# Will this change to a Trainium2 kernel pass its check?

The kernel runs 3 model parts in a row (gemma270, modernb, openelm) on the 8 cores of one Trainium2 chip. It is written with Tile and Bass and kept as a source tree under src/, which a build step joins into one file. The check builds it, runs it in the instruction-level simulator with the race detector on, and compares the outputs with a reference. The source before the change passes.

## The change

~~~diff
--- a/src/common/stream.py
+++ b/src/common/stream.py
@@ -1,8 +1,15 @@
 from src.common.arena import BF16
-RING = 12
+RING, PIECE, WINDOW = 32, 5 * 1024, 3
+class Load:
+    def __init__(self, tensor, dst, src, span):
+        self.tensor, self.dst, self.src, self.span = tensor, dst, src, span
+    def pieces(self):
+        count = self.dst.shape[1]
+        step = max(1, PIECE * count // (self.span.stop - self.span.start))
+        return [slice(i, min(i + step, count)) for i in range(0, count, step)]
 class Stream:
     def __init__(self, k):
-        self.k, self.shelf, self.loads, self.sent, self.live = k, k.arena.shelf["ring"], [], 0, {}
+        self.k, self.shelf, self.loads, self.sent, self.piece, self.live = k, k.arena.shelf["ring"], [], 0, 0, {}
         self.sems = [k.tc.alloc_semaphore(f"stream{i}") for i in range(RING)]
     def plan(self, name, shape, src, rows=None, view=None):
         size = 2
@@ -12,24 +19,38 @@
             self.shelf.reopen()
         first = self.shelf.at
         tensor = self.shelf.put(name, shape, BF16)
-        self.loads.append((tensor, view(tensor[:]) if view else tensor[:rows], src, range(first, self.shelf.at)))
+        self.loads.append(Load(tensor, view(tensor[:]) if view else tensor[:rows], src, range(first, self.shelf.at)))
         return tensor
-    def send(self, most=None):
-        k = self.k
-        while self.sent < len(self.loads) and most != 0:
-            tensor, dst, src, span = self.loads[self.sent]
-            if any(span.start < other.stop and other.start < span.stop for other in self.live.values()):
+    def ready(self, most):
+        out = []
+        for load in self.loads[self.sent : self.sent + (most or len(self.loads))]:
+            if any(load.span.start < other.stop and other.start < load.span.stop for other in self.live.values()):
                 break
-            sem = self.sems[self.sent % RING]
-            with k.tc.tile_critical(name=f"stream{self.sent}", done={(sem, 16): [tensor[:]]}):
-                k.nc.sync.dma_start(dst, src).then_inc(sem, 16)
-            self.live[tensor.name] = span
-            self.sent += 1
-            most = most and most - 1
-    def free(self, *tensors):
+            self.live[load.tensor.name] = load.span
+            out.append(load)
+        return out
+    def send(self, most=None, behind=()):
+        nc, loads, table, under_way = self.k.nc, self.ready(most), {}, []
+        if not loads:
+            return
+        with self.k.tc.tile_critical(name=f"stream{self.sent}", done=table):
+            if behind:
+                nc.sync.keepalive_nop([nc.sync.lower_ap(t[:]) for t in behind])
+            for load in loads:
+                for piece in load.pieces():
+                    if len(under_way) >= WINDOW:
+                        nc.sync.wait_ge(*under_way[-WINDOW])
+                    sem = self.sems[self.piece % RING]
+                    under_way.append((sem, 16 * sum(sem is other for other, _ in under_way) + 16))
+                    nc.sync.dma_start(load.dst[:, piece], load.src[:, piece]).then_inc(sem, 16)
+                    table[under_way[-1]] = [load.tensor[:]]
+                    self.piece += 1
+                self.sent += 1
+            table[under_way[-1]].extend(t[:] for t in behind)
+    def free(self, *tensors, behind=()):
         for tensor in tensors:
             del self.live[tensor.name]
-        self.send()
+        self.send(behind=behind)
 def packed(matrix, rows=128):
     return matrix.rearrange("(p c) n -> p c n", p=rows)
 def blocks(matrix, rows=128):
--- a/src/gemma/config.py
+++ b/src/gemma/config.py
@@ -3,12 +3,12 @@
 HT = 16
 EPS = 1e-6
 class Group:
-    def __init__(self, name, first, count):
+    def __init__(self, name, first, count, turns):
         self.name, self.first, self.n = name, first, count
+        self.turns = turns
         self.tiles = range(first // 32, (first + count) // 32)
         self.keys = range(first // 16, (first + count) // 16)
-        self.half = HT // 4
-A, B = Group("a", 0, 64), Group("b", 64, 96)
+A, B = Group("a", 0, 64, 2), Group("b", 64, 96, 4)
 GROUPS = (A, B)
 OWNER = [g for g in GROUPS for _ in g.keys]
 ENTER = {A: (0, 1, 2), B: (3, 4, 5)}
@@ -19,8 +19,8 @@
 TURN = (4, 5)
 MIX = 6
 OUT = {A: (7, 6), B: (7, 6)}
-GATE = {A: (0, 1, 2, 3), B: (4, 5, 2, 3)}
-DOWN = {A: (0, 1), B: (6, 7)}
+GATE = {A: ((0, 2), (1, 3)), B: ((4, 5), (0, 2), (1, 3), (4, 5))}
+DOWN = {A: (6, 7), B: (0, 1)}
 def runs(b):
     tiles = list(range(2 * b + 2))
     return [tiles[i : i + 4] for i in range(0, len(tiles), 4)]
--- a/src/gemma/gate.py
+++ b/src/gemma/gate.py
@@ -4,26 +4,18 @@
 from src.gemma.config import CH, GATE, HT
 ACT = mybir.ActivationFunctionType
 ALU = mybir.AluOpType
-def project(k, l, t, w):
-    nc, n = k.nc, t.n
-    banks = [k.arena.bank[i] for i in GATE[t.g]]
-    with Section(k, f"g{l}_gate_{t.g.name}") as s:
-        made = []
-        for i in range(HT // 4):
-            gel, own = t.gel[i % 2], banks[2 * (i % 2) : 2 * (i % 2) + 2]
-            if i > 1:
-                s.wait(nc.tensor, made[i - 2])
-            for bank, wt in zip(own, (w.gate, w.up)):
-                for j in range(4):
-                    for ch in range(CH):
-                        mm = nc.tensor.matmul(wide(bank, [4, n])[:, j, :], wt[:, ch, 4 * i + j :: HT], t.h[:, ch, :], start=ch == 0, stop=ch == CH - 1)
-                if wt is w.gate:
-                    s.wait(nc.scalar, s.pe(mm))
-            upped = s.pe(mm)
-            if i > 1:
-                s.wait(nc.scalar, made[i - 2])
-            gelled = s.act(nc.scalar.activation(gel[:], wide(own[0], [4, n]), ACT.Gelu_apprx_tanh))
-            s.wait(nc.vector, upped, gelled)
-            made.append(s.dve(nc.vector.tensor_tensor(t.hid[:, 4 * i : 4 * i + 4, :], gel[:], wide(own[1], [4, n]), ALU.mult)))
-        s.ends(pe=[w.gate, w.up, t.h, *banks], act=[banks[0], banks[2], *t.gel], dve=[banks[1], banks[3], *t.gel, t.hid])
+def project(k, l, t, w, i):
+    nc, n, gel, tiles = k.nc, t.n, t.gel[i % 2], HT // t.g.turns
+    bg, bu = (k.arena.bank[j] for j in GATE[t.g][i])
+    with Section(k, f"g{l}_gate_{t.g.name}{i}") as s:
+        for bank, wt in ((bg, w.gate), (bu, w.up)):
+            for j in range(tiles):
+                for ch in range(CH):
+                    mm = nc.tensor.matmul(wide(bank, [tiles, n])[:, j, :], wt[:, ch, tiles * i + j :: HT], t.h[:, ch, :], start=ch == 0, stop=ch == CH - 1)
+            if wt is w.gate:
+                s.wait(nc.scalar, s.pe(mm))
+        gelled = s.act(nc.scalar.activation(gel[:], wide(bg, [tiles, n]), ACT.Gelu_apprx_tanh))
+        s.wait(nc.vector, s.pe(mm), gelled)
+        s.dve(nc.vector.tensor_tensor(t.hid[:, tiles * i : tiles * i + tiles, :], gel[:], wide(bu, [tiles, n]), ALU.mult))
+        s.ends(pe=[w.gate, w.up, t.h, bg, bu], act=[bg, gel], dve=[bu, gel, t.hid])
 
--- a/src/gemma/plan.py
+++ b/src/gemma/plan.py
@@ -31,7 +31,7 @@
         self.qt = work("g_qt" + s, [P, HALVES, HEADS, n])
         self.qu = work("g_qu" + s, [P, HALVES, HEADS, n])
         end, k.arena.shelf["work"].at = k.arena.shelf["work"].at, back
-        self.gel = [work(f"g_gel{i}" + s, [P, 4, n]) for i in range(2)]
+        self.gel = [work(f"g_gel{i}" + s, [P, HT // g.turns, n]) for i in range(2)]
         self.hid = work("g_hid" + s, [P, HT, n])
         assert k.arena.shelf["work"].at <= end
         k.arena.shelf["work"].at = end
--- a/src/gemma/query.py
+++ b/src/gemma/query.py
@@ -19,20 +19,18 @@
             s.wait(nc.scalar, asked)
             gained = s.act(nc.scalar.activation(t.qg[:, e], pq, ACT.Copy, scale=pl.qnorm.cols[:, e, l : l + 1]))
             s.act(nc.scalar.activation(t.qsq[:, e].rearrange("p b h a -> p h b a"), pq.rearrange("p h (b a) -> p h b a", a=32), ACT.Square))
-            s.wait(nc.gpsimd, gained)
-            cosed = s.pool(nc.gpsimd.tensor_tensor(t.qt[:, e], t.qg[:, e], t.cos[:].unsqueeze(1).broadcast_to([128, HEADS, n]), ALU.mult))
-        s.wait(nc.vector, gained)
+            s.wait(nc.vector, gained)
+            s.dve(nc.vector.tensor_tensor(t.qt[:, e], t.qg[:, e], t.cos[:].unsqueeze(1).broadcast_to([128, HEADS, n]), ALU.mult))
         for e in range(HALVES):
             turned = s.dve(nc.vector.tensor_tensor(t.qu[:, e], t.qg[:, 1 - e], t.sin[:, e, :].unsqueeze(1).broadcast_to([128, HEADS, n]), ALU.mult))
-        s.wait(nc.vector, turned, cosed)
+        s.wait(nc.vector, turned)
         for e in range(HALVES):
             split = [a[:, e].rearrange("p h (b a) -> p h b a", a=32) for a in (t.qt, t.qu)]
             s.dve(nc.vector.tensor_tensor(t.q[:, e].rearrange("p b h a -> p h b a"), *split, ALU.add))
         s.ends(
             pe=[w.q, t.h, *banks],
             act=[*banks, t.qg, t.qsq, pl.qnorm.cols],
-            pool=[t.qg, t.cos, t.qt],
-            dve=[t.qg, t.sin, t.qt, t.qu, t.q],
+            dve=[t.qg, t.cos, t.sin, t.qt, t.qu, t.q],
         )
 def roots(k, l, t):
     nc, c, n, bank = k.nc, k.c, t.n, k.arena.bank[ROWS[t.g]]
--- a/src/schedule.py
+++ b/src/schedule.py
@@ -1,3 +1,4 @@
+from functools import partial
 from src.common import consts, exchange, gains, matrices
 from src.common.arena import BF16, Arena
 from src.common.order import Lanes
@@ -31,11 +32,10 @@
     pid = nc.sync.partition_id()
     for g in GROUPS:
         load.rows(k, pl.tok[g], pid)
-    k.stream.send(2)
+    k.stream.send(3)
     load.small(k, pid)
     for g in GROUPS:
         load.turns(k, pl.tok[g], pid)
-    k.stream.send()
     consts.build(k)
     nc.scalar.preload_act_table_set("natural_log_exp_and_others")
     for g in GROUPS:
@@ -51,7 +51,6 @@
 def gemma(k, l):
     nc, pl, w = k.nc, k.g, k.gw[l]
     a, b = (pl.tok[g] for g in GROUPS)
-    last = l == 1
     for t in (a, b):
         kv.project(k, l, t, w)
         exchange.gather(
@@ -60,29 +59,34 @@
             (pl.vals[t.g][:], t.vs[:], "R (c p) f -> S (R p) c f", {"p": 16}),
         )
         query.project(k, l, t, w)
+    for t in (a, b):
         query.roots(k, l, t)
-    k.stream.free(w.k, w.v, w.q)
-    for t in (a, b):
-        for i in t.g.tiles:
-            attn.score(k, l, t, i)
-            attn.turn(k, l, t, i)
-            attn.mix(k, l, t, i)
-    for t in (a, b):
-        proj.out(k, l, t, w)
-        norm.post(k, f"g{l}_out", t, OUT[t.g], pl.norm[2 + l])
-        norm.pre(k, f"g{l}_out", t, OUT[t.g][1], pl.norm[4 + l])
+    k.stream.free(w.k, w.v, w.q, behind=[pl.keys[B], pl.vals[B]])
+    score, turn, mix = ({i: partial(f, k, l, t, i) for t in (a, b) for i in t.g.tiles} for f in (attn.score, attn.turn, attn.mix))
+    score[0](), score[1](), turn[0](), score[2](), mix[0](), turn[1](), mix[1]()
+    proj.out(k, l, a, w)
+    score[3](), turn[2]()
+    norm.post(k, f"g{l}_out", a, OUT[A], pl.norm[2 + l])
+    mix[2](), score[4](), turn[3]()
+    norm.pre(k, f"g{l}_out", a, OUT[A][0], pl.norm[4 + l])
+    mix[3](), turn[4](), mix[4]()
+    proj.out(k, l, b, w)
     k.stream.free(w.o)
+    norm.post(k, f"g{l}_out", b, OUT[B], pl.norm[2 + l])
+    norm.pre(k, f"g{l}_out", b, OUT[B][1], pl.norm[4 + l])
     nc.scalar.preload_act_table_set("gelu_apprx_tanh_and_others")
     for t in (a, b):
-        gate.project(k, l, t, w)
+        for i in range(t.g.turns):
+            gate.project(k, l, t, w, i)
     k.stream.free(w.gate, w.up)
     nc.scalar.preload_act_table_set("natural_log_exp_and_others")
     for t in (a, b):
         proj.down(k, l, t, w)
+    k.stream.free(w.down)
+    for t in (a, b):
         norm.post(k, f"g{l}_down", t, DOWN[t.g], pl.norm[6 + l])
-        if not last:
+        if l == 0:
             norm.pre(k, f"g{l}_down", t, DOWN[t.g][1], pl.norm[1])
-    k.stream.free(w.down)
 def modernb(k):
     nc, pl, w = k.nc, k.m, k.mw
     a, b = (k.g.tok[g] for g in GROUPS)
~~~

## Review

The diff changes the stream's semaphores, its piecewise loads, bank numbers in config.py, and the order of steps in schedule.py. Where in src/ are stream, GATE, DOWN, OUT, half and the banks used?

~~~text
$ grep -rnE 'stream|GATE|DOWN|OUT\b|\.half|RING|bank\[|MIX|TURN\b|SCORE|ROWS' src
src/modernb/norm.py:9:    x, stat, flat, h, bank = pl.own if n == OWN else pl.halo, pl.stat[n], pl.flat[n], pl.h[n], k.arena.bank[NORM[n]]
src/modernb/norm.py:27:    nc, pl, bank = k.nc, k.m, k.arena.bank[RESIDUAL]
src/modernb/config.py:13:SCORE, TURN = (7, 0, 1), (2, 3, 4)
src/modernb/config.py:14:MIX, OUT, MEAN, SUMS = 5, 6, 7, 0
src/modernb/config.py:15:GATE = (1, 2, 3, 4)
src/modernb/config.py:16:DOWN, ROWS = 5, 6
src/modernb/mlp.py:4:from src.modernb.config import CH, DOWN, GATE, HT, OWN, ROWS
src/modernb/mlp.py:9:    banks = [k.arena.bank[i] for i in GATE]
src/modernb/mlp.py:33:    by, br = (k.arena.bank[i] for i in (DOWN, ROWS))
src/modernb/attn.py:4:from src.modernb.config import ALL, HALO, MIX, OWN, PAIRS, RUNS, SCORE, TURN
src/modernb/attn.py:10:    banks = [k.arena.bank[i] for i in SCORE]
src/modernb/attn.py:26:    banks = [k.arena.bank[i] for i in TURN]
src/modernb/attn.py:42:    nc, pl, bank = k.nc, k.m, k.arena.bank[MIX]
src/modernb/plan.py:3:from src.common.stream import blocks, packed
src/modernb/plan.py:43:            return k.stream.plan("m_w" + name, [P, rows // P, cols], split(k.ins["modernb_w_" + name][:, :]))
src/modernb/enter.py:33:    banks = [k.arena.bank[i] for i in banks]
src/modernb/enter.py:53:    nc, pl, bank = k.nc, k.m, k.arena.bank[bank]
src/modernb/qkv.py:9:    raw, rot = ([k.arena.bank[i] for i in banks] for banks in (KEYS, TURNED))
src/modernb/qkv.py:33:    raw, rot = (k.arena.bank[i] for i in QUERY)
src/modernb/qkv.py:53:    banks = [k.arena.bank[i] for n in (HALO, OWN) for i in VALS[n]]
src/modernb/qkv.py:57:                pv = wide(k.arena.bank[VALS[n][i]], [384])[:n]
src/modernb/out.py:5:from src.modernb.config import CH, D, EPS, MEAN, OUT, OWN, PAIRS, SUMS
src/modernb/out.py:9:    by, bm, bs = (k.arena.bank[i] for i in (OUT, MEAN, SUMS))
src/schedule.py:4:from src.common.stream import Stream
src/schedule.py:6:from src.gemma.config import A, B, D, DOWN, ENTER, GROUPS, OUT
src/schedule.py:14:        self.stream = Stream(self)
src/schedule.py:34:    k.stream.send(2)
src/schedule.py:38:    k.stream.send()
src/schedule.py:43:    gains.turn(k, pl.norm, k.arena.bank[6])
src/schedule.py:48:    gains.turn(k, pl.knorm, k.arena.bank[6])
src/schedule.py:49:    gains.turn(k, pl.qnorm, k.arena.bank[7])
src/schedule.py:64:    k.stream.free(w.k, w.v, w.q)
src/schedule.py:72:        norm.post(k, f"g{l}_out", t, OUT[t.g], pl.norm[2 + l])
src/schedule.py:73:        norm.pre(k, f"g{l}_out", t, OUT[t.g][1], pl.norm[4 + l])
src/schedule.py:74:    k.stream.free(w.o)
src/schedule.py:78:    k.stream.free(w.gate, w.up)
src/schedule.py:82:        norm.post(k, f"g{l}_down", t, DOWN[t.g], pl.norm[6 + l])
src/schedule.py:84:            norm.pre(k, f"g{l}_down", t, DOWN[t.g][1], pl.norm[1])
src/schedule.py:85:    k.stream.free(w.down)
src/schedule.py:95:    gains.turn(k, pl.norm, k.arena.bank[4])
(124 lines in all)
~~~

The grep listed uses in schedule.py and the modernb files, cut at 40 of 124 lines, so the gemma uses remain open. What is the old order in schedule.py, with the entry, and where do sends stand relative to small loads?

~~~text
$ cat -n src/schedule.py | sed -n '1,80p'
1	from src.common import consts, exchange, gains, matrices
2	from src.common.arena import BF16, Arena
3	from src.common.order import Lanes
4	from src.common.stream import Stream
5	from src.gemma import attn, gate, kv, load, norm, plan, proj, query, rows
6	from src.gemma.config import A, B, D, DOWN, ENTER, GROUPS, OUT
7	from src.modernb import attn as m_attn, enter, mlp as m_mlp, norm as m_norm, out as m_out, plan as m_plan, qkv as m_qkv
8	from src.modernb.config import HALO, OWN
9	from src.openelm import attn as e_attn, cache, mlp as e_mlp, out as e_out, plan as e_plan, qkv as e_qkv
10	class Kernel:
11	    def __init__(self, tc, ins, outs):
12	        self.tc, self.nc, self.ins, self.outs = tc, tc.nc, ins, outs
13	        self.arena, self.lanes = Arena(tc.nc), Lanes(tc)
14	        self.stream = Stream(self)
15	        self.c, self.sq = consts.Consts(self), matrices.Matrices(self)
16	        self.turn64 = self.sq.turn
17	        self.g = plan.Plan(self)
18	        self.gw = [plan.Weights(self, l) for l in range(2)]
19	        self.m, self.mw = m_plan.Plan(self), m_plan.Weights(self)
20	        self.e, self.ew = e_plan.Plan(self), e_plan.Weights(self)
21	def run(tc, ins, outs):
22	    with tc.manual_schedule():
23	        k = Kernel(tc, ins, outs)
24	        start(k)
25	        for l in range(2):
26	            gemma(k, l)
27	        modernb(k)
28	        openelm(k)
29	def start(k):
30	    nc, pl = k.nc, k.g
31	    pid = nc.sync.partition_id()
32	    for g in GROUPS:
33	        load.rows(k, pl.tok[g], pid)
34	    k.stream.send(2)
35	    load.small(k, pid)
36	    for g in GROUPS:
37	        load.turns(k, pl.tok[g], pid)
38	    k.stream.send()
39	    consts.build(k)
40	    nc.scalar.preload_act_table_set("natural_log_exp_and_others")
41	    for g in GROUPS:
42	        load.enter(k, pl.tok[g])
43	    gains.turn(k, pl.norm, k.arena.bank[6])
44	    for g in GROUPS:
45	        norm.pre(k, "g0", pl.tok[g], ENTER[g][2], pl.norm[0])
46	    for g in GROUPS:
47	        load.angles(k, pl.tok[g])
48	    gains.turn(k, pl.knorm, k.arena.bank[6])
49	    gains.turn(k, pl.qnorm, k.arena.bank[7])
50	    load.mask(k)
51	def gemma(k, l):
52	    nc, pl, w = k.nc, k.g, k.gw[l]
53	    a, b = (pl.tok[g] for g in GROUPS)
54	    last = l == 1
55	    for t in (a, b):
56	        kv.project(k, l, t, w)
57	        exchange.gather(
58	            k.tc,
59	            (pl.keys[t.g][:].rearrange("p r e n -> p r (e n)"), t.ks[:].rearrange("p e n -> p (e n)"), "R p f -> S p R f", {}),
60	            (pl.vals[t.g][:], t.vs[:], "R (c p) f -> S (R p) c f", {"p": 16}),
61	        )
62	        query.project(k, l, t, w)
63	        query.roots(k, l, t)
64	    k.stream.free(w.k, w.v, w.q)
65	    for t in (a, b):
66	        for i in t.g.tiles:
67	            attn.score(k, l, t, i)
68	            attn.turn(k, l, t, i)
69	            attn.mix(k, l, t, i)
70	    for t in (a, b):
71	        proj.out(k, l, t, w)
72	        norm.post(k, f"g{l}_out", t, OUT[t.g], pl.norm[2 + l])
73	        norm.pre(k, f"g{l}_out", t, OUT[t.g][1], pl.norm[4 + l])
74	    k.stream.free(w.o)
75	    nc.scalar.preload_act_table_set("gelu_apprx_tanh_and_others")
76	    for t in (a, b):
77	        gate.project(k, l, t, w)
78	    k.stream.free(w.gate, w.up)
79	    nc.scalar.preload_act_table_set("natural_log_exp_and_others")
80	    for t in (a, b):
~~~

The same grep result leaves the stream's own body unread. How does the old stream.py place tensors in the ring shelf, count its semaphores and test overlap in plan and send?

~~~text
$ cat -n src/common/stream.py | sed -n '1,50p'
1	from src.common.arena import BF16
2	RING = 12
3	class Stream:
4	    def __init__(self, k):
5	        self.k, self.shelf, self.loads, self.sent, self.live = k, k.arena.shelf["ring"], [], 0, {}
6	        self.sems = [k.tc.alloc_semaphore(f"stream{i}") for i in range(RING)]
7	    def plan(self, name, shape, src, rows=None, view=None):
8	        size = 2
9	        for n in shape[1:]:
10	            size *= n
11	        if self.shelf.at + size > self.shelf.end:
12	            self.shelf.reopen()
13	        first = self.shelf.at
14	        tensor = self.shelf.put(name, shape, BF16)
15	        self.loads.append((tensor, view(tensor[:]) if view else tensor[:rows], src, range(first, self.shelf.at)))
16	        return tensor
17	    def send(self, most=None):
18	        k = self.k
19	        while self.sent < len(self.loads) and most != 0:
20	            tensor, dst, src, span = self.loads[self.sent]
21	            if any(span.start < other.stop and other.start < span.stop for other in self.live.values()):
22	                break
23	            sem = self.sems[self.sent % RING]
24	            with k.tc.tile_critical(name=f"stream{self.sent}", done={(sem, 16): [tensor[:]]}):
25	                k.nc.sync.dma_start(dst, src).then_inc(sem, 16)
26	            self.live[tensor.name] = span
27	            self.sent += 1
28	            most = most and most - 1
29	    def free(self, *tensors):
30	        for tensor in tensors:
31	            del self.live[tensor.name]
32	        self.send()
33	def packed(matrix, rows=128):
34	    return matrix.rearrange("(p c) n -> p c n", p=rows)
35	def blocks(matrix, rows=128):
36	    return matrix.rearrange("(c p) n -> p c n", p=rows)
37	def couples(matrix, rows=128):
38	    return matrix.rearrange("(c p e) n -> p c e n", p=rows, e=2)
~~~

The reads show the old stream giving each load its own critical and one of 12 semaphores in turn, value 16. The new one can use several semaphores and window waits in one critical, with values counted per semaphore from 16 up. Which files implement tile_critical's done and keepalive_nop?

~~~text
$ grep -rnE 'done=|done:|def tile_critical|keepalive_nop|def alloc_semaphore|manual_schedule|\bdone\b' lib/concourse
(library or docs, not printed)
~~~

The schedule read shows Lanes taken from common/order.py, and gate and query sections rely on it. How does that file count the engine semaphores and turn ends into completion and ordering?

~~~text
$ cat -n src/common/order.py | sed -n '1,60p'
1	LANES = ("pe", "act", "dve", "pool", "load")
2	SETS = 8
3	class Lanes:
4	    def __init__(self, tc):
5	        self.sets = [{lane: tc.alloc_semaphore(f"s{i}_{lane}") for lane in LANES} for i in range(SETS)]
6	        self.turn = 0
7	    def next(self):
8	        self.turn += 1
9	        return self.sets[self.turn % SETS]
10	class Section:
11	    def __init__(self, k, name):
12	        self.k, self.name = k, name
13	        self.count, self.seen, self.table = dict.fromkeys(LANES, 0), {}, {}
14	    def __enter__(self):
15	        self.sems = self.k.lanes.next()
16	        self.guard = self.k.tc.tile_critical(name=self.name, done=self.table)
17	        self.guard.__enter__()
18	        return self
19	    def __exit__(self, *error):
20	        return self.guard.__exit__(*error)
21	    def mark(self, lane, inst, by=1):
22	        inst.then_inc(self.sems[lane], by)
23	        self.count[lane] += by
24	        return lane, self.count[lane]
25	    def pe(self, inst):
26	        return self.mark("pe", inst)
27	    def act(self, inst):
28	        return self.mark("act", inst)
29	    def dve(self, inst):
30	        return self.mark("dve", inst)
31	    def pool(self, inst):
32	        return self.mark("pool", inst)
33	    def load(self, inst):
34	        return self.mark("load", inst, 16)
35	    def wait(self, engine, *points):
36	        for lane, n in points:
37	            if self.seen.get((id(engine), lane), 0) < n:
38	                self.seen[id(engine), lane] = n
39	                engine.wait_ge(self.sems[lane], n)
40	    def done(self, point, *tensors):
41	        lane, n = point
42	        self.table.setdefault((self.sems[lane], n), []).extend(t[:] for t in tensors)
43	    def ends(self, **lanes):
44	        for lane in LANES:
45	            if self.count[lane]:
46	                self.done((lane, self.count[lane]), *lanes.pop(lane, ()))
47	        assert not lanes, f"{self.name}: no marks on {list(lanes)}"
~~~

The diff shows that attention steps are now interleaved between groups and with proj.out and norms. Which tiles and banks do score, turn and mix in gemma/attn.py use for each i?

~~~text
$ cat -n src/gemma/attn.py | sed -n '1,75p'
1	from concourse import mybir
2	from src.common.arena import wide
3	from src.common.order import Section
4	from src.gemma.config import HALVES, HEADS, MIX, OWNER, SCORE, TURN, runs
5	ACT = mybir.ActivationFunctionType
6	ALU = mybir.AluOpType
7	AX = mybir.AxisListType
8	def score(k, l, t, b):
9	    nc, pl, c, own = k.nc, k.g, k.c, b - t.g.tiles[0]
10	    keys, p, stat = pl.keys, pl.p[b % 2], pl.stat[b % 2]
11	    banks = [k.arena.bank[i] for i in SCORE[b]]
12	    rq, top, floor = t.rq[:, own : own + 1], stat[:, 3:4], stat[:, 4:5]
13	    with Section(k, f"g{l}_score{b}") as s:
14	        for i, run in enumerate(runs(b)):
15	            g, out, last = OWNER[run[0]], wide(banks[i], [128 * len(run)]), run[-1] == 2 * b + 1
16	            lo = 16 * (run[0] - g.keys[0])
17	            for e in range(HALVES):
18	                kk = keys[g][:, :, e, lo : lo + 16 * len(run)].rearrange("p r (c a) -> p c r a", a=16)
19	                mm = nc.tensor.matmul(out, t.q[:, e, own].rearrange("p h a -> p (h a)"), kk, start=e == 0, stop=e == 1)
20	                if last and e == 0:
21	                    nc.tensor.matmul(out[:, 128 * len(run) - 256 :], c.ident(), pl.causal[:], start=False, stop=False)
22	            scored = s.pe(mm)
23	            s.wait(nc.vector, scored)
24	            topped = s.dve(nc.vector.tensor_reduce(stat[:, i : i + 1], out, AX.X, ALU.max))
25	        s.wait(nc.vector, topped)
26	        if len(banks) > 1:
27	            topped = s.dve(nc.vector.tensor_reduce(top, stat[:, : len(banks)], AX.X, ALU.max))
28	            s.wait(nc.vector, topped)
29	        floored = s.dve(nc.vector.scalar_tensor_tensor(floor, top if len(banks) > 1 else stat[:, 0:1], -1.0, rq, ALU.mult, ALU.mult))
30	        s.wait(nc.scalar, floored)
31	        for i, run in enumerate(runs(b)):
32	            out = wide(banks[i], [128 * len(run)])
33	            s.act(nc.scalar.activation(p[:, 128 * run[0] : 128 * run[-1] + 128], out, ACT.Exp, bias=floor, scale=rq, accum_out=stat[:, 5 + i : 6 + i]))
34	        seen = [keys[g] for g in dict.fromkeys(OWNER[run[0]] for run in runs(b))]
35	        s.ends(pe=[t.q, *seen, c.eye, pl.causal, *banks], dve=[*banks, stat, t.rq], act=[*banks, p, stat, t.rq])
36	def turn(k, l, t, b):
37	    nc, pl, c = k.nc, k.g, k.c
38	    p, pt, diag, stat = (a[b % 2] for a in (pl.p, pl.pt, pl.diag, pl.stat))
39	    banks = [k.arena.bank[i] for i in TURN]
40	    with Section(k, f"g{l}_turn{b}") as s:
41	        n = len(runs(b))
42	        total, inv = stat[:, 8:9], stat[:, 9:10]
43	        if n > 1:
44	            s.wait(nc.vector, s.dve(nc.vector.tensor_reduce(total, stat[:, 5 : 5 + n], AX.X, ALU.add)))
45	        s.wait(nc.vector, s.dve(nc.vector.reciprocal(inv, total if n > 1 else stat[:, 5:6])))
46	        s.wait(nc.tensor, s.dve(nc.vector.tensor_scalar(diag[:], c.ident(), inv, None, ALU.mult)))
47	        copied = []
48	        for i, run in enumerate(runs(b)):
49	            out = wide(banks[i % 2], [len(run), 128])
50	            if i > 1:
51	                s.wait(nc.tensor, copied[i - 2])
52	            for j, kt in enumerate(run):
53	                mm = nc.tensor.matmul(out[:, j, :], p[:, 128 * kt : 128 * kt + 128], diag[:], start=True, stop=True)
54	            turned = s.pe(mm)
55	            dst = pt[:, run[0] : run[-1] + 1, :]
56	            if i % 2:
57	                s.wait(nc.vector, turned)
58	                copied.append(s.dve(nc.vector.tensor_copy(dst, out)))
59	            else:
60	                s.wait(nc.scalar, turned)
61	                copied.append(s.act(nc.scalar.activation(dst, out, ACT.Copy)))
62	        s.ends(pe=[p, diag, *banks[:n]], dve=[stat, c.eye, diag, *([pt, banks[1]] if n > 1 else [])], act=[pt, banks[0]])
63	def mix(k, l, t, b):
64	    nc, pl, own = k.nc, k.g, b - t.g.tiles[0]
65	    vals, pt, bank = pl.vals, pl.pt[b % 2], k.arena.bank[MIX]
66	    with Section(k, f"g{l}_mix{b}") as s:
67	        out = wide(bank, [HALVES, HEADS, 32])
68	        for e in range(HALVES):
69	            for kt in range(2 * b + 2):
70	                v = vals[OWNER[kt]][:, kt - OWNER[kt].keys[0], e::2]
71	                mm = nc.tensor.matmul(out[:, e].rearrange("p h a -> p (h a)"), v, pt[:, kt, :], start=kt == 0, stop=kt == 2 * b + 1)
72	        s.wait(nc.vector, s.pe(mm))
73	        s.dve(nc.vector.tensor_copy(t.mix[:, :, :, 32 * own : 32 * own + 32], out))
74	        seen = [vals[g] for g in dict.fromkeys(OWNER[: 2 * b + 2])]
75	        s.ends(pe=[*seen, pt, bank], dve=[bank, t.mix])
~~~

The diff doubles gel for A, leaves its size for B and keeps an assertion on the work shelf. Where does gemma/plan.py place gel, hid, qt, qu and the other tiles, and in which order are the weights planned?

~~~text
$ cat -n src/gemma/plan.py | sed -n '1,78p'
1	from src.common.arena import F32, P
2	from src.common.gains import Gains
3	from src.common.stream import couples, packed
4	from src.gemma.config import CH, D, GROUPS, HALVES, HEADS, HT
5	class Tokens:
6	    def __init__(self, k, g):
7	        work, n, s = k.arena.shelf["work"].put, g.n, "_" + g.name
8	        self.g, self.n = g, n
9	        self.rows = work("g_rows" + s, [n, D])
10	        self.turns = work("g_turns" + s, [n, 2, P])
11	        self.x = work("g_x" + s, [P, CH, n], F32)
12	        self.sq = work("g_sq" + s, [P, CH, n])
13	        self.rs = work("g_rs" + s, [P, n], F32)
14	        self.y = work("g_y" + s, [P, CH, n], F32)
15	        self.h = work("g_h" + s, [P, CH, n])
16	        self.cos = work("g_cos" + s, [P, n])
17	        self.sin = work("g_sin" + s, [P, 2, n])
18	        self.kg = work("g_kg" + s, [P, HALVES, n])
19	        self.ksq = work("g_ksq" + s, [P, HALVES, n])
20	        self.kt = work("g_kt" + s, [P, HALVES, n], F32)
21	        self.ku = work("g_ku" + s, [P, HALVES, n], F32)
22	        self.rk = work("g_rk" + s, [P, n], F32)
23	        self.ks = work("g_ks" + s, [P, HALVES, n])
24	        self.vs = work("g_vs" + s, [n, 256])
25	        self.q = work("g_q" + s, [P, HALVES, n // 32, HEADS, 32])
26	        self.rq = work("g_rq" + s, [P, n // 32], F32)
27	        self.mix = work("g_mix" + s, [P, HALVES, HEADS, n])
28	        back = k.arena.shelf["work"].at
29	        self.qg = work("g_qg" + s, [P, HALVES, HEADS, n])
30	        self.qsq = work("g_qsq" + s, [P, HALVES, n // 32, HEADS, 32])
31	        self.qt = work("g_qt" + s, [P, HALVES, HEADS, n])
32	        self.qu = work("g_qu" + s, [P, HALVES, HEADS, n])
33	        end, k.arena.shelf["work"].at = k.arena.shelf["work"].at, back
34	        self.gel = [work(f"g_gel{i}" + s, [P, 4, n]) for i in range(2)]
35	        self.hid = work("g_hid" + s, [P, HT, n])
36	        assert k.arena.shelf["work"].at <= end
37	        k.arena.shelf["work"].at = end
38	class Plan:
39	    def __init__(self, k):
40	        work, wire, const = (k.arena.shelf[n].put for n in ("work", "wire", "const"))
41	        self.tok = {g: Tokens(k, g) for g in GROUPS}
42	        self.p = [work(f"g_p{i}", [P, 1280]) for i in range(2)]
43	        self.pt = [work(f"g_pt{i}", [P, 10, P]) for i in range(2)]
44	        self.diag = [work(f"g_diag{i}", [P, P]) for i in range(2)]
45	        self.stat = [work(f"g_stat{i}", [P, 16], F32) for i in range(2)]
46	        self.keys = {g: wire(f"g_keys_{g.name}", [P, 8, HALVES, g.n]) for g in GROUPS}
47	        self.vals = {g: wire(f"g_vals_{g.name}", [P, g.n // 16, 256]) for g in GROUPS}
48	        self.causal = const("g_causal", [P, 256])
49	        self.places = const("g_places", [P, 257], F32)
50	        self.norm = Gains(k, "g_norm", ["gemma270_g_" + n for n in ("a", "a2", "m", "m2")], D, True, 1.0, D**0.5)
51	        self.qnorm = Gains(k, "g_qnorm", ["gemma270_g_qn"], 256, False, 0.0, 16.0 * 0.0625)
52	        self.knorm = Gains(k, "g_knorm", ["gemma270_g_kn"], 256, False, 0.0, 16.0)
53	class Weights:
54	    def __init__(self, k, layer):
55	        def plan(name, rows, cols, split=packed, view=None):
56	            return k.stream.plan(f"g{layer}_{name}", [P, rows // P, cols], split(k.ins["gemma270_w_" + name][layer, :, :]), view=view)
57	        self.k, self.v, self.q = plan("k", D, 256), plan("v", D, 256), plan("q", D, 1024)
58	        self.o = plan("o", 1024, D, couples, lambda t: t.rearrange("p (h e) n -> p h e n", e=2))
59	        self.gate, self.up, self.down = plan("gate", D, 2048), plan("up", D, 2048), plan("down", 2048, D)
~~~

The grep pointed to tile_rust.pyi lines 667, 734 and 849. The gel and hid bytes fit (A 4096 of 4096, B 4608 of 6144), and attn's b%2 buffers stay paired. What rules does done set for values and reuse of semaphores?

~~~text
$ cat -n lib/concourse/tile_rust.pyi | sed -n '846,925p'
(library or docs, not printed)
~~~

Order.py counts each section from zero and reuses 8 sets. Which banks, reads and writes do norm.py, proj.py and query.py use?

~~~text
$ grep -rnE '^[A-Z, ]+ = |bank|s\.ends|pe=|act=|dve=|pool=|load=|s\.wait|broadcast_to' src/gemma
src/gemma/proj.py:5:ACT = mybir.ActivationFunctionType
src/gemma/proj.py:11:def project(k, name, t, banks, pairs, read):
src/gemma/proj.py:12:    nc, n, bank = k.nc, t.n, k.arena.bank[banks[0]]
src/gemma/proj.py:14:        y = wide(bank, [CH, n])
src/gemma/proj.py:18:        s.wait(nc.scalar, s.pe(mm))
src/gemma/proj.py:20:        s.ends(pe=[*read, bank], act=[bank, t.sq])
src/gemma/norm.py:6:ALU = mybir.AluOpType
src/gemma/norm.py:7:def post(k, name, t, banks, gain):
src/gemma/norm.py:9:    by, bs = (k.arena.bank[i] for i in banks)
src/gemma/norm.py:15:        s.wait(nc.vector, normed)
src/gemma/norm.py:17:        s.ends(pe=[t.sq, c.ones, bs], act=[bs, t.rs, c.epsilon], dve=[by, t.rs, t.y, t.x, k.g.norm.cols])
src/gemma/norm.py:18:def pre(k, name, t, bank, gain):
src/gemma/norm.py:19:    nc, n, c, bank = k.nc, t.n, k.c, k.arena.bank[bank]
src/gemma/norm.py:21:        total = wide(bank, [n])
src/gemma/norm.py:25:        s.ends(pe=[t.sq, c.ones, bank], act=[t.x, t.sq, bank, t.rs, c.epsilon], dve=[t.x, t.rs, t.h, k.g.norm.cols])
src/gemma/query.py:6:ACT = mybir.ActivationFunctionType
src/gemma/query.py:7:ALU = mybir.AluOpType
src/gemma/query.py:10:    banks = [k.arena.bank[i] for i in QUERY[t.g]]
src/gemma/query.py:13:            pq = wide(banks[e], [HEADS, n])
src/gemma/query.py:19:            s.wait(nc.scalar, asked)
src/gemma/query.py:22:            s.wait(nc.gpsimd, gained)
src/gemma/query.py:23:            cosed = s.pool(nc.gpsimd.tensor_tensor(t.qt[:, e], t.qg[:, e], t.cos[:].unsqueeze(1).broadcast_to([128, HEADS, n]), ALU.mult))
src/gemma/query.py:24:        s.wait(nc.vector, gained)
src/gemma/query.py:26:            turned = s.dve(nc.vector.tensor_tensor(t.qu[:, e], t.qg[:, 1 - e], t.sin[:, e, :].unsqueeze(1).broadcast_to([128, HEADS, n]), ALU.mult))
src/gemma/query.py:27:        s.wait(nc.vector, turned, cosed)
src/gemma/query.py:31:        s.ends(
src/gemma/query.py:32:            pe=[w.q, t.h, *banks],
src/gemma/query.py:33:            act=[*banks, t.qg, t.qsq, pl.qnorm.cols],
src/gemma/query.py:34:            pool=[t.qg, t.cos, t.qt],
src/gemma/query.py:35:            dve=[t.qg, t.sin, t.qt, t.qu, t.q],
src/gemma/query.py:38:    nc, c, n, bank = k.nc, k.c, t.n, k.arena.bank[ROWS[t.g]]
src/gemma/query.py:40:        rows = wide(bank, [n // 32])
src/gemma/query.py:45:        s.ends(pe=[t.qsq, c.ones, bank], act=[bank, t.rq, c.epsilon])
src/gemma/config.py:1:D, CH = 640, 5
src/gemma/config.py:2:HEADS, HALVES = 4, 2
src/gemma/config.py:3:HT = 16
src/gemma/config.py:4:EPS = 1e-6
src/gemma/config.py:11:A, B = Group("a", 0, 64), Group("b", 64, 96)
src/gemma/config.py:12:GROUPS = (A, B)
src/gemma/config.py:13:OWNER = [g for g in GROUPS for _ in g.keys]
(123 lines in all)
~~~

The stub did not show done's rules. proj.py line 12 picks banks[0] and norm.py line 9 picks both banks of its pair, while score[3] and turn[2] now stand between proj.out and norm.post of group A. Which banks are in SCORE, QUERY and ROWS of config.py, and is half still used?

~~~text
$ grep -rnE '^(SCORE|QUERY|ROWS|KEYS|VALS|TURN|MIX|OUT|KEY|K[A-Z]*|V[A-Z]*|R[A-Z]*|Q[A-Z]*) = |\.half|    [0-9]: \(|nc, n, half|work\.|sync\.|dma_start|HT|g\.n\b' src/gemma
src/gemma/proj.py:4:from src.gemma.config import CH, DOWN, HALVES, HEADS, HT, OUT
src/gemma/proj.py:10:    project(k, f"g{l}_down_{t.g.name}", t, DOWN[t.g], [(w.down[:, i, :], t.hid[:, i, :]) for i in range(HT)], [w.down, t.hid])
src/gemma/config.py:3:HT = 16
src/gemma/config.py:10:        self.half = HT // 4
src/gemma/config.py:15:KV = {A: (0, 1, 2), B: (5, 6, 7)}
src/gemma/config.py:16:QUERY = {A: (3, 4), B: (0, 1)}
src/gemma/config.py:17:ROWS = {A: 2, B: 7}
src/gemma/config.py:18:SCORE = {0: (0,), 1: (1,), 2: (2, 3), 3: (0, 1), 4: (2, 3, 0)}
src/gemma/config.py:19:TURN = (4, 5)
src/gemma/config.py:20:MIX = 6
src/gemma/config.py:21:OUT = {A: (7, 6), B: (7, 6)}
src/gemma/gate.py:4:from src.gemma.config import CH, GATE, HT
src/gemma/gate.py:12:        for i in range(HT // 4):
src/gemma/gate.py:19:                        mm = nc.tensor.matmul(wide(bank, [4, n])[:, j, :], wt[:, ch, 4 * i + j :: HT], t.h[:, ch, :], start=ch == 0, stop=ch == CH - 1)
src/gemma/plan.py:4:from src.gemma.config import CH, D, GROUPS, HALVES, HEADS, HT
src/gemma/plan.py:7:        work, n, s = k.arena.shelf["work"].put, g.n, "_" + g.name
src/gemma/plan.py:35:        self.hid = work("g_hid" + s, [P, HT, n])
src/gemma/plan.py:46:        self.keys = {g: wire(f"g_keys_{g.name}", [P, 8, HALVES, g.n]) for g in GROUPS}
src/gemma/plan.py:47:        self.vals = {g: wire(f"g_vals_{g.name}", [P, g.n // 16, 256]) for g in GROUPS}
src/gemma/load.py:20:        s.load(k.nc.sync.dma_start(dst[q::2, :], src[first:last, bass.ds(pid * 2 + q, 1), :]))
src/gemma/load.py:27:        s.load(nc.sync.dma_start(pl.places[:, :256], keys[0:1, :].broadcast_to([128, 256])))
src/gemma/load.py:28:        s.load(nc.sync.dma_start(pl.places[:, 256:], own[bass.ds(pid, 1), :].rearrange("o p -> p o"), allow_slow_non_contiguous=True))
~~~

config.py closes the bank hazard for bank 7: score[3] uses 0 and 1, turn 4 and 5, mix 6, while proj.out uses 7. The grep shows half set at config.py line 10 with no use in src/gemma. Which tensors, shapes, views and shelf sizes does the ring have, and where are they freed?

~~~text
$ grep -rnE 'stream\.(plan|free)|"ring"|Shelf\(|def reopen|couples\(|blocks\(|packed\(|[=,(] ?plan\("|self\.end|, D = |^D,|^D =|INNER|self\.[a-z, .]+ = .*plan\(|view=' src
src/modernb/config.py:1:D, CH = 768, 6
src/modernb/plan.py:43:            return k.stream.plan("m_w" + name, [P, rows // P, cols], split(k.ins["modernb_w_" + name][:, :]))
src/modernb/plan.py:44:        self.k, self.q, self.v = (plan(n, D, D) for n in "kqv")
src/modernb/plan.py:45:        self.o = plan("o", D, D, blocks)
src/modernb/plan.py:46:        self.gate, self.up, self.down = plan("gate", D, 1152), plan("up", D, 1152), plan("down", 1152, D)
src/schedule.py:64:    k.stream.free(w.k, w.v, w.q)
src/schedule.py:74:    k.stream.free(w.o)
src/schedule.py:78:    k.stream.free(w.gate, w.up)
src/schedule.py:85:    k.stream.free(w.down)
src/schedule.py:116:    k.stream.free(w.k, w.q, w.v)
src/schedule.py:121:    k.stream.free(w.o)
src/schedule.py:123:    k.stream.free(w.gate, w.up)
src/schedule.py:125:    k.stream.free(w.down)
src/schedule.py:136:    k.stream.free(w.kpast)
src/schedule.py:143:    k.stream.free(w.q, w.k, w.v)
src/schedule.py:147:    k.stream.free(w.vals)
src/gemma/config.py:1:D, CH = 640, 5
src/gemma/plan.py:55:        def plan(name, rows, cols, split=packed, view=None):
src/gemma/plan.py:56:            return k.stream.plan(f"g{layer}_{name}", [P, rows // P, cols], split(k.ins["gemma270_w_" + name][layer, :, :]), view=view)
src/gemma/plan.py:57:        self.k, self.v, self.q = plan("k", D, 256), plan("v", D, 256), plan("q", D, 1024)
src/gemma/plan.py:58:        self.o = plan("o", 1024, D, couples, lambda t: t.rearrange("p (h e) n -> p h e n", e=2))
src/gemma/plan.py:59:        self.gate, self.up, self.down = plan("gate", D, 2048), plan("up", D, 2048), plan("down", 2048, D)
src/common/arena.py:11:    "ring": (97 * 1024, 110 * 1024),
src/common/arena.py:17:        self.first, self.at, self.end = arena.base + first, arena.base + first, arena.base + first + size
src/common/arena.py:18:    def reopen(self):
src/common/arena.py:26:        assert self.at <= self.end, f"shelf {self.name} is full at {name}: {self.at - self.end} bytes over"
src/common/arena.py:34:        self.shelf = {name: Shelf(self, name) for name in MAP}
src/common/stream.py:5:        self.k, self.shelf, self.loads, self.sent, self.live = k, k.arena.shelf["ring"], [], 0, {}
src/common/stream.py:7:    def plan(self, name, shape, src, rows=None, view=None):
src/common/stream.py:33:def packed(matrix, rows=128):
src/common/stream.py:35:def blocks(matrix, rows=128):
src/common/stream.py:37:def couples(matrix, rows=128):
src/openelm/config.py:1:D, CH = 1536, 12
src/openelm/plan.py:50:        ins, plan = k.ins, k.stream.plan
src/openelm/plan.py:52:        self.kpast = plan("e_kpast", [P, PAIRS, KT * 64], past[0], rows=ROWS)
src/openelm/plan.py:53:        self.vals = plan("e_vals", [P, PAIRS, KT * 64], past[1], rows=ROWS)
src/openelm/plan.py:54:        self.q, self.k, self.v = (plan("e_w" + n, [P, CH, w], packed(ins["openelm_w_" + n][:, :])) for n, w in (("q", 768), ("k", 192), ("v", 192)))
src/openelm/plan.py:55:        self.o = plan("e_wo", [P, QT, D], blocks(ins["openelm_w_o"][:, :]))
src/openelm/plan.py:56:        self.gate, self.up = (plan("e_w" + n, [P, CH, HT * HP], packed(ins["openelm_w_" + n][:, :])) for n in ("gate", "up"))
src/openelm/plan.py:57:        self.down = plan("e_wdown", [HP, HT, D], packed(ins["openelm_w_down"][:, :], HP))
~~~

That leaves open how Tile treats a semaphore that appears in the done of two criticals, and what a tensor listed under several entries means. Which lines in docs/ state those rules for done?

~~~text
$ grep -rnE 'done=|`done`|done.*semaphore|semaphore.*(reuse|clear|zero|reset)|keepalive' docs
(library or docs, not printed)
~~~

The docs grep (02-tile.md line 147) says that done values count from the section's entry, that sections may share a semaphore, and that a tile under several keys needs them all. The ring holds 110 KiB (arena.py line 11). exchange.gather's body and the shape of openelm's past[0] stayed unread and open. Does the changed kernel pass the check?

## Verdict

1. Stream: each load had one semaphore and one section; now pieces use 32 semaphores and several loads share a section. Each piece is listed in the table for its tensor, and 02-tile.md line 147 makes a reader await every key and permits shared semaphores. The window wait names a piece issued earlier in the same section, so it cannot wait for a later one.
2. Semaphore reuse after 32 pieces: a gemma layer has 1+1+3+2+5+5+4 = 21 pieces in 85 KiB, against a 110 KiB ring, so piece n+32 likely follows the release of piece n's memory.
3. Sync now waits at the keepalive for keys[B] and vals[B]; both gathers stand earlier in program order. The body of exchange.gather was not read, so a block there is unlikely but open.
4. Banks: proj.out holds bank 7 across score[3] (0, 1) and turn[2] (4, 5); mix uses 6. Down uses 6 and 0 with sums in 7 and 1.
5. attn.py's b % 2 tiles: score[2] follows turn[0], score[4] follows turn[2], turn[2] follows mix[0], turn[3] follows mix[1], turn[4] follows mix[2].
6. query.py: the vector engine waits for each gained half, and the last turned wait precedes the sums.
7. gel and hid take 4096 of 4096 bytes for A and 4608 of 6144 for B.
8. The slicing of openelm's past sources on dimension 1 stays open, likely sound. The heaviest risk, item 2, likely comes out safe.

Forecast: passes.

## The check

~~~text
tile_stack_gemma270_modernb_openelm.py: 36 modules, 1565 lines
Relative error of output 0 in the simulator: 5.852e-03
Relative error of output 1 in the simulator: 6.634e-03
Relative error of output 2 in the simulator: 6.999e-03
1 passed
~~~

## What the pass rests on

The kernel passes. In stream.py each piece's semaphore point lists its tensor, so a reader awaits them all. Which lines in docs/ speak of DMA completion order?

~~~text
$ grep -rnE 'out of order|in order|same queue|FIFO|completion order|RaceCondition|race detector' docs/trainium-docs
(library or docs, not printed)
~~~

The earlier docs grep placed the done rules in 02-tile.md near lines 135 to 170, read only as single cut lines. What do the full lines say of how long Tile takes a section's accesses to last?

~~~text
$ cat -n docs/trainium-docs/programming-models/02-tile.md | sed -n '132,176p'
(library or docs, not printed)
~~~

05-dma-engines.md line 425 says that, where descriptors share both the SDMA engine and its queue, the completion of a later one guarantees that an earlier one has finished reading but not writing. By 02-tile.md line 147, the section is through with a tile only once each key that lists it has been reached. By line 157, for a semaphore listed in done=, Tile raises the body's own wait_ge by what the semaphore had counted when the section began, and it delays an increment until the earlier section has made its full count; line 174 excepts increments from other cores. The stream's increments come from this core's own DMAs. Does listing the tensor only at its last piece race?

In stream.py each piece's semaphore point lists load.tensor, so a reader waits for all pieces. The patch lists the tensor only at its last piece and keeps the other points with no tiles. The window wait before piece n covers piece n-3 and older, so the two pieces before the last stay unordered with the reader. w.q has 3 pieces (chunks 0-1, 2-3, 4), so the matmuls of query.project that read chunks 0 to 3 should race with the DMA writes of pieces 0 and 1 on the sync queue.

~~~diff
--- a/src/common/stream.py
+++ b/src/common/stream.py
@@ -43,7 +43,7 @@
                     sem = self.sems[self.piece % RING]
                     under_way.append((sem, 16 * sum(sem is other for other, _ in under_way) + 16))
                     nc.sync.dma_start(load.dst[:, piece], load.src[:, piece]).then_inc(sem, 16)
-                    table[under_way[-1]] = [load.tensor[:]]
+                    table[under_way[-1]] = [load.tensor[:]] if piece.stop == load.dst.shape[1] else []
                     self.piece += 1
                 self.sent += 1
             table[under_way[-1]].extend(t[:] for t in behind)
~~~

Data race: the race detector should report RaceCondition between a sync DMA write of an early piece of g0_q and a tensor-engine matmul that reads g0_q in query.project of layer 0.

~~~text
tile_stack_gemma270_modernb_openelm.py: 36 modules, 1565 lines
Relative error of output 0 in the simulator: 5.852e-03
Relative error of output 1 in the simulator: 6.634e-03
Relative error of output 2 in the simulator: 6.999e-03
1 passed
~~~

That patch passed, so the per-piece listing is not what this check needs; why was not shown, and the detector likely orders DMAs of one queue. In gate.py each new section lets the vector engine read bank bu after waiting for the up matmuls. Does the check report a race once that one wait is gone?

In gate.project the vector wait on s.pe(mm) orders the product's read of bank bu behind the last up matmul of the same section. By 02-tile.md line 169, ordering the instructions inside such a body is the kernel's own task, done by waits and drains. The patch keeps the mark and its count, so that later sections still wait for the matmuls, and drops the vector engine's wait. The gelled point follows only the gate matmuls, thus the tensor_tensor should read bu while the tensor engine still writes it, first in section g0_gate_a0 on bank 2.

~~~diff
--- a/src/gemma/gate.py
+++ b/src/gemma/gate.py
@@ -15,7 +15,8 @@
             if wt is w.gate:
                 s.wait(nc.scalar, s.pe(mm))
         gelled = s.act(nc.scalar.activation(gel[:], wide(bg, [tiles, n]), ACT.Gelu_apprx_tanh))
-        s.wait(nc.vector, s.pe(mm), gelled)
+        s.pe(mm)
+        s.wait(nc.vector, gelled)
         s.dve(nc.vector.tensor_tensor(t.hid[:, tiles * i : tiles * i + tiles, :], gel[:], wide(bu, [tiles, n]), ALU.mult))
         s.ends(pe=[w.gate, w.up, t.h, bg, bu], act=[bg, gel], dve=[bu, gel, t.hid])
 
~~~

Data race: the race detector should report RaceCondition between an up matmul of the tensor engine that writes bank 2 and the vector tensor_tensor that reads it in g0_gate_a0.

~~~text
tile_stack_gemma270_modernb_openelm.py: 36 modules, 1566 lines
E   concourse.bass_interp.WorkerRaceCondition: Worker process crashed during simulation: 1 (exit code 1), 2 (exit code 1), 3 (exit code 1), 4 (exit code 1), 5 (exit code 1), 6 (exit code 1), 7 (exit code 1), 8 (exit code 1)
E   Worker 1 raised bass_rust.PsumBankConflict: PSUM bank conflict (core 0): DVE READ(bank2) and the earlier PE WRITE(bank2) both use PSUM bank 2, partitions 0-31, and nothing orders them: the earlier instruction is PE instruction #449 and engine DVE is only synchronized with PE instructions through #410. Two engines may not access one 2048-byte PSUM bank within the same 32-partition quadrant at the same time, reads included and whether or not their bytes overlap (here partitions 0-127 on PE and 0-127 on DVE): the bank is one single-ported RAM per partition and the hardware does not arbitrate. On trn2 the NEFF runs to completion and NRT reports TRAINIUM_NC_ERROR_TYPE_PSUM_COLLISION (NRT_EXEC_COMPLETED_WITH_ERR, code 1004), a colliding read can return corrupted data and a colliding Activation or DVE write is mostly dropped; measured for every pairing of a PE write, an Activation read or write and a DVE read or write in one block, clean across quadrants and across banks. Order the two with a semaphore wait, or put them on different banks. (neuron-cc's scheduler fences such pairs, in a 
E   Prior Instruction I-1355 :  PE Matmult out=[dt.float32@bank2_set+448:[[512, 128], [1, 64]]] in=[dt.bfloat16@timed_kernel/g_h_a_109_set+192:[[320, 128], [1, 64]], dt.bfloat16@timed_kernel/g0_up_180_set+6151:[[10240, 128], [16, 128]]] start_tensor_calc=False stop_tensor_calc=False tile_size=(128, 128) tile_position=(0, 0)  layer=timed_kernel
E   Current Instruction I-1359 : DVE TensorTensor wait:S[s4_act]>=7 out=[dt.bfloat16@timed_kernel/g_hid_a_128_set:[[1024, 128], [1, 512]]] in=[dt.bfloat16@timed_kernel/g_gel0_a_126_set:[[512, 128], [1, 512]], dt.float32@bank2_set:[[512, 128], [1, 512]]] op=AluOpType.mult  update:S[s4_dve]++1 layer=timed_kernel
E   Prior WRITE AP: PhysicalAccessPattern(ap=[[512, 128], [1, 64]], offset=448, dtype=dt.float32, dynamic_ap_info=None, memref='bank2', memsetref='bank2_set', shape_register=None, bass_ap=None)
E   Current READ AP: PhysicalAccessPattern(ap=[[512, 128], [1, 512]], offset=0, dtype=dt.float32, dynamic_ap_info=None, memref='bank2', memsetref='bank2_set', shape_register=None, bass_ap=None)
E   Prior Instruction Traceback:
E     File "test_sim_stack_gemma270_modernb_openelm.py", line 1161, in test_tile_stack_gemma270_modernb_openelm
E       _rtest()
E     File "test_sim_stack_gemma270_modernb_openelm.py", line 867, in test_tile_stack_gemma270_modernb_openelm
E       _ret = tile_stack_gemma270_modernb_openelm_kernel(tc, ins, outs)
E     File "src/main.py:12, in tile_stack_gemma270_modernb_openelm_kernel
E       schedule__run(tc, ins, outs)
E     File "src/schedule.py:27, in schedule__run
E       schedule__gemma(k, l)
E     File "src/schedule.py:80, in schedule__gemma
E       gemma_gate__project(k, l, t, w, i)
E     File "src/gemma/gate.py:14, in gemma_gate__project
E       mm = nc.tensor.matmul(common_arena__wide(bank, [tiles, n])[:, j, :], wt[:, ch, tiles * i + j :: gemma_config__HT], t.h[:, ch, :], start=ch == 0, stop=ch == gemma_config__CH - 1)
E   Current Instruction Traceback:
E     File "test_sim_stack_gemma270_modernb_openelm.py", line 1161, in test_tile_stack_gemma270_modernb_openelm
E       _rtest()
E     File "test_sim_stack_gemma270_modernb_openelm.py", line 867, in test_tile_stack_gemma270_modernb_openelm
E       _ret = tile_stack_gemma270_modernb_openelm_kernel(tc, ins, outs)
E     File "src/main.py:12, in tile_stack_gemma270_modernb_openelm_kernel
E       schedule__run(tc, ins, outs)
E     File "src/schedule.py:27, in schedule__run
E       schedule__gemma(k, l)
E     File "src/schedule.py:80, in schedule__gemma
E       gemma_gate__project(k, l, t, w, i)
E     File "src/gemma/gate.py:20, in gemma_gate__project
E       s.dve(nc.vector.tensor_tensor(t.hid[:, tiles * i : tiles * i + tiles, :], gel[:], common_arena__wide(bu, [tiles, n]), gemma_gate__ALU.mult))
E   (The other workers' errors are in this exception's `raised`, and on stderr.)
1 failed
~~~

## Why

The changed kernel passed. In gate.py, the vector engine's tensor_tensor reads bank bu behind a wait on the mark of the last up matmul. With that wait dropped and the mark kept, Worker 1 raised PsumBankConflict on bank 2: DVE was synchronized with PE instructions through #410, while the earlier write was #449. The runs do not isolate what the rest of the pass rests on, such as the shared stream semaphores or the new order of attention steps.

The first try slipped in taking the two pieces before the last as unordered with the reader: with load.tensor listed only at its last piece, the check passed; the output does not show why.

To carry away: in gate.project, the product's read of the up bank held behind the wait on the up matmuls and failed without it.

Read before the verdict: src/schedule.py:1-80, src/common/stream.py:1-50, src/common/order.py:1-60, src/gemma/attn.py:1-75, src/gemma/plan.py:1-78, lib/concourse/tile_rust.pyi:846-925.
